# Will this change to a Trainium2 kernel pass its check?

The kernel runs 3 model parts in a row (aimv2, helium, llama1b) on the 8 cores of one Trainium2 chip. It is written with Tile and Bass and kept as a source tree under src/, which a build step joins into one file. The check builds it, runs it in the instruction-level simulator with the race detector on, and compares the outputs with a reference. The source before the change passes.

## The change

~~~diff
--- a/src/aimv2/config.py
+++ b/src/aimv2/config.py
@@ -1,13 +1,11 @@
 from src.common.dims import ALL8, CORES, P
 T, D, HIDDEN = 512, 1024, 2816
 TILES = T // P
-TOKENS = T // CORES
 KD = D // P
 HC = HIDDEN // CORES
 KH = -(-HC // P)
 EPS, SCALE, ROOT = 1e-05, 0.088388348, 32.0
 SHARDS = {
-    "aimv2_x": (ALL8, None),
     "aimv2_w_q": (None, ALL8),
     "aimv2_w_k": (None, ALL8),
     "aimv2_w_v": (None, ALL8),
--- a/src/aimv2/loads.py
+++ b/src/aimv2/loads.py
@@ -1,20 +1,23 @@
-from src.aimv2.config import HC, rows_of
-from src.common.dims import P
+import concourse.bass as bass
+from src.aimv2.config import HC, TILES, rows_of
+from src.common.dims import P, cols
 from src.common.stream import cut
 def tall(w):
     return w[:, :].rearrange("(k p) c -> p k c", p=P)
 def tokens(kit):
-    yield kit.arena("a.x")[:], kit.ins["aimv2_x"][:, :]
+    for t in range(TILES):
+        yield kit.arena("a.x", t)[:], kit.ins["aimv2_x"][cols(t), :]
 def projections(kit):
     for i, name in ((1, "aimv2_w_k"), (0, "aimv2_w_q"), (2, "aimv2_w_v")):
         yield kit.arena("a.w_qkv")[:, :, i, :], tall(kit.ins[name])
 def output(kit):
     yield kit.arena("a.w_o")[:], tall(kit.ins["aimv2_w_o"])
+    yield kit.arena("a.xr")[:], kit.ins["aimv2_x"][:, bass.ds(kit.core * P, P)].rearrange("(t p) c -> p t c", p=P)
 def hidden(kit):
     w = kit.arena("a.w_gu")
     for i, name in enumerate(("aimv2_w_gate", "aimv2_w_up")):
-        yield from cut(w[:, :, i, :], tall(kit.ins[name]), 1, 4)
+        yield from cut(w[:, :, i, :], tall(kit.ins[name]), 1, 2)
     w = kit.arena("a.w_d")
     for f in range(w.shape[1]):
-        yield from cut(w[: rows_of(f), f, :], kit.ins["aimv2_w_down"][f * P : min(HC, (f + 1) * P), :], 1, 2)
+        yield w[: rows_of(f), f, :], kit.ins["aimv2_w_down"][f * P : min(HC, (f + 1) * P), :]
 
--- a/src/aimv2/norm_in.py
+++ b/src/aimv2/norm_in.py
@@ -1,30 +1,21 @@
-from src.aimv2.config import D, EPS, KD, ROOT, TOKENS
+from src.aimv2.config import D, EPS, KD, ROOT
 from src.aimv2.plan import IN
 from src.common.columns import columns
 from src.common.dims import ALU, BF16, P, cols
-from src.common.exchange import GATHER, SCATTER
 from src.common.norm import inverse_root, square_sum
-from src.common.transpose import copy_out, flip
-def turn_raw(kit):
-    x, xT = kit.arena("a.x"), kit.arena("a.xT")
-    bank = kit.arena.bank(IN, [P, KD, TOKENS], BF16)
-    flip(kit, bank, [x[:, cols(k)] for k in range(KD)], rows=TOKENS)
-    copy_out(kit, xT[:], bank[:], "act")
-    kit.exchange.send(kit.arena("a.x_all")[:], xT[:], SCATTER)
-def squares(kit):
-    square_sum(kit, kit.arena("a.stats")[:, 0:1], kit.arena("a.x")[:], kit.arena("a.xn")[:], "act")
-def root(kit):
-    stats = kit.arena("a.stats")
+from src.common.transpose import flip
+def squares(kit, t):
+    square_sum(kit, kit.arena("a.stats", t)[:, 0:1], kit.arena("a.x", t)[:], kit.arena("a.xn", t)[:], "act")
+def root(kit, t):
+    stats = kit.arena("a.stats", t)
     inverse_root(kit, stats[:, 1:2], stats[:, 0:1], D, EPS)
-def scale(kit):
-    x, xn, stats = (kit.arena(n) for n in ("a.x", "a.xn", "a.stats"))
+def scale(kit, t):
+    x, xn, stats = (kit.arena(n, t) for n in ("a.x", "a.xn", "a.stats"))
     kit.nc.vector.tensor_scalar(xn[:], x[:], stats[:, 1:2], ROOT, ALU.mult, ALU.mult)
-def turn(kit, half):
-    n, xn, hT = KD // 2, kit.arena("a.xn"), kit.arena("a.hT")
-    tiles = slice(half * n, half * n + n)
-    bank = kit.arena.bank(IN, [P, n, TOKENS], BF16)
-    flip(kit, bank, [xn[:, cols(half * n + k)] for k in range(n)], rows=TOKENS)
-    gain = columns(kit, "aimv2_g_a")[:, tiles].unsqueeze(2).to_broadcast([P, n, TOKENS])
-    kit.nc.vector.tensor_tensor(hT[:, tiles], bank[:], gain, ALU.mult)
-    kit.exchange.send(kit.arena("a.h_all", half)[:], hT[:, tiles].rearrange("p k t -> p (k t)"), GATHER)
+def turn(kit, t):
+    xn, hT = kit.arena("a.xn", t), kit.arena("a.hT")
+    bank = kit.arena.bank(IN, [P, KD, P], BF16)
+    flip(kit, bank, [xn[:, cols(k)] for k in range(KD)])
+    gain = columns(kit, "aimv2_g_a").unsqueeze(2).to_broadcast([P, KD, P])
+    kit.nc.vector.tensor_tensor(hT[:, :, cols(t)], bank[:], gain, ALU.mult)
 
--- a/src/aimv2/outproj.py
+++ b/src/aimv2/outproj.py
@@ -1,4 +1,4 @@
-from src.aimv2.config import KD, TOKENS
+from src.aimv2.config import KD
 from src.aimv2.plan import OUT, SUMS
 from src.common.columns import column
 from src.common.dims import ACT, F32, P
@@ -7,10 +7,10 @@
 from src.common.message import send_squares
 from src.common.transpose import copy_out
 def project(kit, t):
-    arena, n = kit.arena, P // TOKENS
+    arena = kit.arena
     mix, w, msg = arena("a.mix_all", t), arena("a.w_o"), arena("a.x1_msg", t)
     bank = arena.bank(OUT, [P, P], F32)
-    pairs = [(kit.const.eye[:], arena("a.x_all")[:, t * n : t * n + n, :])]
+    pairs = [(arena("a.xr")[:, t, :], kit.const.eye[:])]
     accumulate(kit, bank[:], pairs + [(w[:, k, :], mix[:, k, :]) for k in range(KD)])
     kit.nc.scalar.activation(msg[:], bank[:], ACT.Copy, scale=column(kit, "aimv2_g_m"))
     kit.exchange.send(arena("a.x1_all", t)[:], msg[:], GATHER)
--- a/src/aimv2/plan.py
+++ b/src/aimv2/plan.py
@@ -1,9 +1,7 @@
-from src.aimv2.config import HC, KD, KH, T, TILES, TOKENS
+from src.aimv2.config import HC, KD, KH, T, TILES
 from src.common.arena import END, START, Buffer
 from src.common.dims import BF16, CORES, F32, P
 RECEIVED = [
-    Buffer("a.x_all", (CORES, TOKENS), BF16, START, "a.project"),
-    Buffer("a.h_all", (CORES, KD // 2 * TOKENS), BF16, START, "a.query_key a.values", 2, shared=True),
     Buffer("a.mix_all", (CORES, P), BF16, START, "a.project", TILES),
     Buffer("a.x1_all", (CORES, P), BF16, START, "a.up", TILES),
     Buffer("a.x1_sums", (2 * P,), BF16, START, "a.root_x1", TILES, rows=CORES),
@@ -12,18 +10,17 @@
     Buffer("a.y_sums", (2 * P,), BF16, START, END, TILES, rows=CORES),
 ]
 BUFFERS = RECEIVED + [
-    Buffer("a.x", (KD * P,), BF16, START, "a.scale a.turn_raw", rows=TOKENS),
-    Buffer("a.xn", (KD * P,), BF16, "a.squares", "a.turn", rows=TOKENS),
-    Buffer("a.stats", (2,), F32, "a.squares", "a.scale", rows=TOKENS),
-    Buffer("a.xT", (CORES, TOKENS), BF16, "a.turn_raw", END),
-    Buffer("a.hT", (KD, TOKENS), BF16, "a.turn", END),
+    Buffer("a.x", (KD * P,), BF16, START, "a.scale", TILES),
+    Buffer("a.xr", (TILES, P), BF16, START, "a.project"),
+    Buffer("a.stats", (2,), F32, "a.squares", "a.scale", TILES),
+    Buffer("a.xn", (KD * P,), BF16, "a.squares", "a.turn", TILES),
+    Buffer("a.hT", (KD, T), BF16, "a.turn", "a.query_key a.values"),
     Buffer("a.w_qkv", (KD, 3, P), BF16, START, "a.query_key a.values"),
     Buffer("a.w_o", (KD, P), BF16, START, "a.project"),
     Buffer("a.w_gu", (KD, 2, HC), BF16, START, "a.up"),
     Buffer("a.w_d", (KH, KD * P), BF16, START, "a.down"),
     Buffer("a.qT", (T,), BF16, "a.query_key", "a.scores"),
     Buffer("a.kT", (T,), BF16, "a.query_key", "a.scores"),
-    Buffer("a.vT", (T,), BF16, "a.values", "a.values"),
     Buffer("a.v", (TILES, P), BF16, "a.values", "a.mix"),
     Buffer("a.soft", (4,), F32, "a.scores", "a.norm", TILES),
     Buffer("a.p", (T,), BF16, "a.scores", "a.turn_p", TILES),
@@ -44,7 +41,7 @@
     Buffer("a.y_msg", (P,), BF16, "a.fold", END, TILES),
     Buffer("a.y_rows", (CORES, P), BF16, "a.rows", END, TILES),
 ]
-IN, QK, V, VT = (0, 1), (3, 4), (5, 2), (6, 7)
+IN, QK, V = (0, 1), (3, 4), (5, 2)
 SCORE, PT, MIX = (6, 7), (0, 1), (5, 2)
 OUT, SUMS = (0, 1), (7,)
 GATE, UP, HIDT, DOWN = (3, 4), (5, 6), (7,), (0, 1)
--- a/src/aimv2/qkv.py
+++ b/src/aimv2/qkv.py
@@ -1,25 +1,19 @@
-from src.aimv2.config import KD, T, TILES, TOKENS
-from src.aimv2.plan import QK, VT, V
-from src.common.dims import BF16, CORES, F32, P, cols
+from src.aimv2.config import KD, T, TILES
+from src.aimv2.plan import QK, V
+from src.common.dims import F32, P, cols
 from src.common.matmul import accumulate
-from src.common.transpose import copy_out, flip
+from src.common.transpose import copy_out
 QUERY, KEY, VALUE = 0, 1, 2
 HALF = T // 2
-def channels_first(kit, which, half, ring):
-    arena = kit.arena
-    w, senders, n = arena("a.w_qkv"), cols(half, CORES // 2), KD // 2
-    h = [arena("a.h_all", i)[:, senders].rearrange("p r (k t) -> p r k t", t=TOKENS) for i in range(2)]
-    bank = arena.bank(ring, [P, HALF], F32)
-    accumulate(kit, bank[:], [(w[:, k, which, :], h[k // n][:, :, k % n, :]) for k in range(KD)])
-    return bank
 def query_key(kit, which, half):
-    bank = channels_first(kit, which, half, QK)
-    copy_out(kit, kit.arena("a.kT" if which else "a.qT")[:, cols(half, HALF)], bank[:], "act")
+    arena, part = kit.arena, cols(half, HALF)
+    w, hT, bank = arena("a.w_qkv"), arena("a.hT"), arena.bank(QK, [P, HALF], F32)
+    accumulate(kit, bank[:], [(w[:, k, which, :], hT[:, k, part]) for k in range(KD)])
+    copy_out(kit, arena("a.kT" if which else "a.qT")[:, part], bank[:], "act")
 def values(kit, half):
-    bank = channels_first(kit, VALUE, half, V)
-    vT, n = kit.arena("a.vT"), TILES // 2
-    copy_out(kit, vT[:, cols(half, HALF)], bank[:], "act")
-    turned = kit.arena.bank(VT, [P, n, P], BF16)
-    flip(kit, turned, [vT[:, cols(half * n + i)] for i in range(n)])
-    copy_out(kit, kit.arena("a.v")[:, half * n : half * n + n, :], turned[:], "dve")
+    arena, n = kit.arena, TILES // 2
+    w, hT, bank = arena("a.w_qkv"), arena("a.hT"), arena.bank(V, [P, n, P], F32)
+    for i in range(n):
+        accumulate(kit, bank[:, i, :], [(hT[:, k, cols(half * n + i)], w[:, k, VALUE, :]) for k in range(KD)])
+    copy_out(kit, arena("a.v")[:, half * n : half * n + n, :], bank[:], "act")
 
--- a/src/chunks.py
+++ b/src/chunks.py
@@ -1,14 +1,14 @@
 CHUNKS = (
-    ("a.tokens", 1),
+    ("a.tokens", 4),
     ("a.projections", 3),
-    ("a.output", 1),
-    ("a.hidden", 14),
-    ("h.projections", 18),
-    ("h.output", 8),
-    ("l.keys", 8),
-    ("l.projections", 12),
-    ("l.values", 8),
-    ("l.output", 8),
+    ("a.output", 2),
+    ("a.hidden", 7),
+    ("h.projections", 10),
+    ("h.output", 4),
+    ("l.keys", 4),
+    ("l.projections", 6),
+    ("l.values", 4),
+    ("l.output", 4),
 )
 def loads(name):
     at = 0
--- a/src/common/columns.py
+++ b/src/common/columns.py
@@ -1,32 +1,35 @@
 from src.common.arena import END, START, Buffer
 from src.common.dims import BF16, F32, P
-NAMES = (("aimv2_g_a", 8), ("aimv2_g_m", 1), ("helium_g_a", 16), ("llama1b_g_a", 16), ("llama1b_cos", 1), ("llama1b_sin", 1))
-TOTAL = sum(n for _, n in NAMES)
-BUFFERS = [
-    Buffer("g.rows", (P,), BF16, START, "g.turn", rows=TOTAL),
-    Buffer("g.columns", (TOTAL,), F32, "g.turn", END),
-]
-def load(kit):
-    rows, at = kit.arena("g.rows"), 0
-    for name, n in NAMES:
+GROUPS = (
+    (("aimv2_g_a", 8),),
+    (("aimv2_g_m", 1), ("helium_g_a", 16), ("llama1b_g_a", 16), ("llama1b_cos", 1), ("llama1b_sin", 1)),
+)
+TOTALS = [sum(n for _, n in group) for group in GROUPS]
+BUFFERS = [Buffer(f"g.rows{i}", (P,), BF16, START, "g.turn", rows=n) for i, n in enumerate(TOTALS)]
+BUFFERS += [Buffer(f"g.columns{i}", (n,), F32, "g.turn", END) for i, n in enumerate(TOTALS)]
+def load(kit, group):
+    rows, at, queue = kit.arena(f"g.rows{group}"), 0, kit.nc.scalar if group else kit.nc.sync
+    for name, n in GROUPS[group]:
         values = kit.ins[name]
         if len(values.shape) == 1:
-            kit.nc.scalar.dma_start(rows[at : at + n, :], values[:].rearrange("(k p) -> k p", p=P))
+            queue.dma_start(rows[at : at + n, :], values[:].rearrange("(k p) -> k p", p=P))
         else:
             width = values.shape[1]
             many = values[0:1, :].unsqueeze(1).to_broadcast([1, P // width, width])
-            kit.nc.scalar.dma_start(rows[at : at + 1, :].rearrange("o (r w) -> o r w", w=width), many)
+            queue.dma_start(rows[at : at + 1, :].rearrange("o (r w) -> o r w", w=width), many)
         at += n
-def turn(kit, ring):
-    bank = kit.arena.bank(ring, [P, TOTAL], BF16)
-    kit.nc.tensor.transpose(bank[:], kit.arena("g.rows")[:], kit.const.eye[:TOTAL, :TOTAL])
-    kit.nc.vector.tensor_copy(kit.arena("g.columns")[:], bank[:])
+def turn(kit, group, ring):
+    n = TOTALS[group]
+    bank = kit.arena.bank(ring, [P, n], BF16)
+    kit.nc.tensor.transpose(bank[:], kit.arena(f"g.rows{group}")[:], kit.const.eye[:n, :n])
+    kit.nc.vector.tensor_copy(kit.arena(f"g.columns{group}")[:], bank[:])
 def columns(kit, name):
-    at = 0
-    for other, n in NAMES:
-        if other == name:
-            return kit.arena("g.columns")[:, at : at + n]
-        at += n
+    for i, group in enumerate(GROUPS):
+        at = 0
+        for other, n in group:
+            if other == name:
+                return kit.arena(f"g.columns{i}")[:, at : at + n]
+            at += n
     raise KeyError(name)
 def column(kit, name, k=0):
     return columns(kit, name)[:, k : k + 1]
--- a/src/helium/loads.py
+++ b/src/helium/loads.py
@@ -6,13 +6,13 @@
     n = kit.ins[name].shape[1]
     return kit.arena("h.w_raw")[:, :, at : at + n], kit.ins[name][:, :].rearrange("(k p) c -> p k c", p=P)
 def projections(kit):
-    yield from cut(*weight(kit, "helium_w_q", 0), 1, 8)
-    yield from cut(*weight(kit, "helium_w_k", HEADS * E), 1, 4)
-    yield from cut(*weight(kit, "helium_w_v", HEADS * E + E), 1, 4)
+    yield from cut(*weight(kit, "helium_w_q", 0), 1, 4)
+    yield from cut(*weight(kit, "helium_w_k", HEADS * E), 1, 2)
+    yield from cut(*weight(kit, "helium_w_v", HEADS * E + E), 1, 2)
     for i, name in enumerate(("helium_cos", "helium_sin")):
         yield kit.arena("h.angles")[:, i], kit.ins[name][:, :].rearrange("(t p) e -> p t e", p=P)
 def output(kit):
     for half in range(2):
         w = kit.ins["helium_w_o"][:, bass.ds(kit.core * P + half * Y, P)]
-        yield from cut(kit.arena("h.w_o")[:, :, half, :], w.rearrange("(k p) c -> p k c", p=P), 1, 4)
+        yield from cut(kit.arena("h.w_o")[:, :, half, :], w.rearrange("(k p) c -> p k c", p=P), 1, 2)
 
--- a/src/llama1b/loads.py
+++ b/src/llama1b/loads.py
@@ -7,14 +7,14 @@
     return cache(kit, "l.v", "llama1b_v_past")
 def cache(kit, buffer, name):
     past = kit.ins[name][:, :, :, :].rearrange("b o (p j) e -> p (b o) (j e)", j=KEYS)
-    return cut(kit.arena(buffer)[:].rearrange("p b j e -> p b (j e)"), past, 1, 8)
+    return cut(kit.arena(buffer)[:].rearrange("p b j e -> p b (j e)"), past, 1, 4)
 def projections(kit):
     w, at = kit.arena("l.w"), 0
     for name in ("llama1b_w_q", "llama1b_w_v", "llama1b_w_k"):
         n = kit.ins[name].shape[1]
-        yield from cut(w[:, :, at : at + n], kit.ins[name][:, :].rearrange("(k p) c -> p k c", p=P), 1, n // 32)
+        yield from cut(w[:, :, at : at + n], kit.ins[name][:, :].rearrange("(k p) c -> p k c", p=P), 1, max(1, n // 64))
         at += n
 def output(kit):
     for g in range(2):
-        yield from cut(kit.arena("l.w_o")[:, g, :], kit.ins["llama1b_w_o"][cols(g), :], 1, 4)
+        yield from cut(kit.arena("l.w_o")[:, g, :], kit.ins["llama1b_w_o"][cols(g), :], 1, 2)
 
--- a/src/order.py
+++ b/src/order.py
@@ -1,34 +1,36 @@
 ORDER = [
-    ("columns",), ("load", 4, False), ("load", 1), ("a.squares",), ("core",), ("a.root",), ("g.turn",), ("a.scale",),
-    ("load", 1), ("a.turn", 0), ("a.turn", 1), ("a.turn_raw",), ("warm", 10), ("consts",), ("warm", 7), ("load", 7),
-    ("a.query_key", 0, 1), ("load", 3), ("a.query_key", 1, 1), ("load", 5), ("a.query_key", 1, 0), ("a.scores", 3),
-    ("load", 1), ("a.scores", 2), ("a.norm", 2), ("load", 1), ("a.query_key", 0, 0), ("load", 2), ("a.values", 0),
-    ("load", 2), ("a.turn_p", 2, "act"), ("load", 5), ("a.norm", 3), ("load", 1), ("a.scores", 0), ("a.scores", 1),
-    ("a.values", 1), ("a.norm", 1), ("a.norm", 0), ("a.mix", 2), ("a.turn_p", 1, "dve"), ("a.mix", 1),
-    ("a.turn_p", 0, "dve"), ("a.turn_p", 3, "dve"), ("load", 1), ("a.mix", 3), ("a.mix", 0), ("h.fold", 1),
-    ("warm", 5), ("h.fold", 2), ("a.project", 2), ("a.sums_x1", 2), ("h.fold", 0), ("h.fold", 3), ("a.project", 1),
-    ("load", 1), ("a.sums_x1", 1), ("a.project", 3), ("a.sums_x1", 3), ("h.fold", 4), ("a.project", 0), ("h.fold", 6),
-    ("a.up", 2), ("load", 2), ("a.root_x1", 2), ("h.fold", 7), ("load", 3), ("a.gate", 2), ("a.root_x1", 1),
-    ("load", 1), ("a.gate", 1), ("load", 2), ("a.activate", 2), ("load", 3), ("a.root_x1", 3), ("load", 1),
-    ("a.activate", 1), ("load", 1), ("a.up", 1), ("load", 1), ("a.sums_x1", 0), ("a.gate", 3), ("load", 1),
-    ("a.finish", 1), ("a.finish", 2), ("load", 1), ("a.turn_hid", 1), ("a.activate", 3), ("a.up", 3),
-    ("a.turn_hid", 2), ("a.finish", 3), ("load", 2), ("a.down", 1), ("a.turn_hid", 3), ("a.down", 2), ("a.down", 3),
-    ("h.fold", 5), ("l.turn_keys", 5, "act"), ("load", 2), ("a.gate", 0), ("a.fold", 1), ("a.root_x1", 0),
-    ("a.sums_y", 1), ("a.fold", 2), ("l.turn_keys", 7, "act"), ("a.sums_y", 2), ("a.activate", 0), ("a.up", 0),
-    ("load", 4), ("a.fold", 3), ("h.root", 0), ("load", 2), ("h.multiply", 0), ("h.multiply", 1), ("a.finish", 0),
-    ("h.rotate", 0), ("load", 1), ("h.turn", 0), ("load", 1), ("a.sums_y", 3), ("load", 1), ("h.scores", 0, 0),
-    ("h.scores", 0, 1), ("l.turn_keys", 6, "dve"), ("h.norm", 0, 0), ("h.norm", 0, 1), ("h.root", 1),
-    ("h.turn_p", 0, 0, "act"), ("h.turn_p", 0, 1, "dve"), ("load", 1), ("l.turn_keys", 4, "act"), ("h.mix", 0),
-    ("h.multiply", 2), ("h.send_mix", 0), ("h.rotate", 1), ("a.turn_hid", 0), ("h.turn", 1), ("load", 1),
-    ("h.root", 2), ("l.turn_keys", 1, "dve"), ("load", 1), ("h.scores", 1, 0), ("l.turn_keys", 0, "act"),
-    ("h.norm", 1, 0), ("load", 4), ("l.collect",), ("l.turn_keys", 2, "act"), ("h.rotate", 2), ("a.down", 0),
-    ("h.turn_p", 1, 0, "act"), ("h.scores", 1, 1), ("h.norm", 1, 1), ("load", 1), ("h.turn", 2), ("l.prepare",),
-    ("h.project", 0), ("h.turn_p", 1, 1, "dve"), ("h.scores", 2, 0), ("load", 1), ("h.send", 0), ("h.scores", 2, 1),
-    ("load", 1), ("l.root",), ("h.mix", 1), ("h.norm", 2, 1), ("load", 2), ("l.multiply",), ("h.send_mix", 1),
-    ("h.norm", 2, 0), ("l.scale",), ("l.turn_keys", 3, "act"), ("l.rotate",), ("h.turn_p", 2, 0, "dve"),
-    ("h.write", 0), ("l.spread",), ("a.fold", 0), ("load", 2), ("h.turn_p", 2, 1, "dve"), ("l.score",), ("h.mix", 2),
-    ("load", 2), ("h.send_mix", 2), ("load", 1), ("l.softmax",), ("h.project", 1), ("l.turn",), ("h.send", 1),
-    ("l.own",), ("a.rows", 1, "dve"), ("l.mix",), ("a.rows", 2, "dve"), ("l.project",), ("h.project", 2),
-    ("a.rows", 3, "dve"), ("a.rows", 0, "act"), ("h.send", 2), ("h.write", 1), ("h.write", 2), ("l.add_up",),
+    ("load", 1, False), ("columns", 1), ("load", 1, False), ("a.squares", 0), ("core",), ("a.root", 0), ("warm", 3),
+    ("load", 2, False), ("columns", 0), ("a.squares", 1), ("load", 3, False), ("a.root", 1), ("a.scale", 0),
+    ("load", 2), ("a.squares", 2), ("a.scale", 1), ("load", 1), ("a.squares", 3), ("a.root", 2), ("g.turn", 0),
+    ("load", 1), ("a.turn", 0), ("load", 1), ("a.scale", 2), ("load", 2), ("a.root", 3), ("a.turn", 1), ("warm", 8),
+    ("load", 1), ("a.scale", 3), ("a.turn", 2), ("a.turn", 3), ("a.query_key", 1, 0), ("load", 1),
+    ("a.query_key", 0, 0), ("a.query_key", 1, 1), ("load", 1), ("a.scores", 1), ("load", 1), ("a.norm", 1),
+    ("a.query_key", 0, 1), ("load", 1), ("a.scores", 0), ("a.scores", 2), ("a.turn_p", 1, "act"), ("g.turn", 1),
+    ("a.norm", 2), ("a.values", 1), ("load", 2), ("a.norm", 0), ("a.values", 0), ("load", 1), ("consts",),
+    ("a.turn_p", 2, "dve"), ("a.mix", 1), ("a.turn_p", 0, "act"), ("a.mix", 2), ("a.scores", 3), ("a.norm", 3),
+    ("a.mix", 0), ("a.turn_p", 3, "act"), ("load", 1), ("a.mix", 3), ("a.project", 1), ("a.sums_x1", 1),
+    ("a.project", 2), ("a.sums_x1", 2), ("load", 3), ("a.project", 0), ("a.sums_x1", 0), ("a.project", 3),
+    ("a.root_x1", 1), ("load", 2), ("a.gate", 1), ("h.fold", 6), ("a.activate", 1), ("a.sums_x1", 3), ("a.up", 1),
+    ("a.finish", 1), ("a.gate", 2), ("h.fold", 5), ("a.turn_hid", 1), ("load", 1), ("a.root_x1", 2), ("load", 2),
+    ("h.fold", 1), ("a.down", 1), ("a.activate", 2), ("h.fold", 4), ("a.up", 2), ("a.up", 0), ("h.fold", 2),
+    ("load", 1), ("a.root_x1", 3), ("load", 1), ("a.gate", 3), ("a.finish", 2), ("h.fold", 7), ("load", 1),
+    ("a.activate", 3), ("a.up", 3), ("load", 1), ("a.turn_hid", 2), ("a.fold", 1), ("a.root_x1", 0), ("a.finish", 3),
+    ("a.sums_y", 1), ("h.fold", 0), ("h.fold", 3), ("a.down", 2), ("a.turn_hid", 3), ("a.gate", 0), ("a.activate", 0),
+    ("a.down", 3), ("h.root", 0), ("h.multiply", 0), ("a.finish", 0), ("l.turn_keys", 0, "act"),
+    ("l.turn_keys", 6, "act"), ("h.rotate", 0), ("load", 1), ("a.fold", 2), ("a.turn_hid", 0), ("h.turn", 0),
+    ("l.turn_keys", 5, "act"), ("load", 1), ("a.sums_y", 2), ("h.scores", 0, 0), ("h.scores", 0, 1), ("a.fold", 3),
+    ("h.norm", 0, 0), ("h.turn_p", 0, 0, "dve"), ("a.sums_y", 3), ("h.norm", 0, 1), ("a.down", 0),
+    ("h.turn_p", 0, 1, "dve"), ("l.turn_keys", 7, "dve"), ("l.turn_keys", 4, "act"), ("h.mix", 0), ("h.send_mix", 0),
+    ("h.root", 1), ("h.multiply", 1), ("h.root", 2), ("h.rotate", 1), ("h.multiply", 2), ("load", 1), ("h.rotate", 2),
+    ("load", 1), ("a.rows", 2, "act"), ("l.collect",), ("a.fold", 0), ("l.turn_keys", 3, "dve"), ("h.turn", 1),
+    ("l.turn_keys", 1, "act"), ("load", 1), ("h.scores", 1, 0), ("h.scores", 1, 1), ("h.norm", 1, 1), ("load", 1),
+    ("h.turn", 2), ("l.prepare",), ("h.project", 0), ("h.norm", 1, 0), ("load", 1), ("h.turn_p", 1, 1, "act"),
+    ("load", 1), ("h.scores", 2, 1), ("l.root",), ("load", 1), ("l.multiply",), ("l.scale",), ("load", 1),
+    ("h.turn_p", 1, 0, "act"), ("l.turn_keys", 2, "act"), ("l.rotate",), ("h.mix", 1), ("h.norm", 2, 1),
+    ("h.send", 0), ("load", 1), ("h.send_mix", 1), ("l.spread",), ("h.scores", 2, 0), ("h.turn_p", 2, 1, "dve"),
+    ("l.score",), ("h.norm", 2, 0), ("load", 1), ("h.turn_p", 2, 0, "act"), ("h.write", 0), ("h.mix", 2),
+    ("l.softmax",), ("h.send_mix", 2), ("a.rows", 3, "act"), ("load", 1), ("l.turn",), ("l.own",), ("l.mix",),
+    ("h.project", 1), ("l.project",), ("h.send", 1), ("h.project", 2), ("h.write", 1), ("a.rows", 0, "dve"),
+    ("h.send", 2), ("a.rows", 1, "dve"), ("h.write", 2), ("l.add_up",), ("warm", 3),
 ]
 
--- a/src/steps.py
+++ b/src/steps.py
@@ -33,12 +33,11 @@
 ]
 STEPS = {
     "load": lambda kit, *args: kit.stream.load(*args),
-    "columns": lambda kit: columns.load(kit),
+    "columns": columns.load,
     "core": lambda kit: setattr(kit, "core", kit.nc.sync.partition_id()),
     "warm": warm.warm,
     "consts": lambda kit: kit.const.rest(),
-    "g.turn": lambda kit: columns.turn(kit, IN),
-    "a.turn_raw": a_in.turn_raw,
+    "g.turn": lambda kit, group: columns.turn(kit, group, IN),
     "a.squares": a_in.squares,
     "a.root": a_in.root,
     "a.scale": a_in.scale,
~~~

## Review

The change rewrites src/aimv2/plan.py: new lifetimes for a.x, a.xr and a.hT, and the bank ring VT is dropped. How does the arena place a Buffer from its birth and death steps, and how does arena.bank hand out PSUM banks?

~~~text
$ cat -n src/common/arena.py | sed -n '1,80p'
1	from typing import NamedTuple
2	from src.common.dims import BANK, P, PSUM, SIZE
3	LIMIT = 190 * 1024
4	START, END = "start", "end"
5	class Buffer(NamedTuple):
6	    name: str
7	    shape: tuple
8	    dtype: object
9	    born: str
10	    dies: str
11	    count: int = 1
12	    rows: int = P
13	    shared: bool = False
14	    @property
15	    def bytes(self):
16	        n = SIZE[self.dtype]
17	        for d in self.shape:
18	            n *= d
19	        return -(-n // 32) * 32
20	    def life(self, index, order):
21	        def places(steps):
22	            if steps in (START, END):
23	                return [-1 if steps == START else len(order)]
24	            if steps.startswith("load:"):
25	                return loading(*map(int, steps.split(":")[1:]), order)
26	            every = self.count == 1 or self.shared
27	            mine = [i for i, s in enumerate(order) if s[0] in steps.split() and (every or s[1] == index)]
28	            assert mine, f"{self.name}: no step {steps} {index}"
29	            return mine
30	        return min(places(self.born)), max(places(self.dies))
31	def loading(first, end, order):
32	    places, done = [], 0
33	    for i, step in enumerate(order):
34	        if step[0] == "load":
35	            if done < end and done + step[1] > first:
36	                places.append(i)
37	            done += step[1]
38	    return places
39	def lay_out(buffers, order):
40	    placed, offsets = [], {}
41	    todo = [(b, i, *b.life(i, order)) for b in buffers for i in range(b.count)]
42	    todo.sort(key=lambda x: (x[2] - x[3], -x[0].bytes))
43	    for b, i, lo, hi in todo:
44	        assert lo <= hi, (b.name, i)
45	        start = 0
46	        for s, e in sorted((s, e) for s, e, l, h in placed if l <= hi and lo <= h):
47	            if start + b.bytes <= s:
48	                break
49	            start = max(start, e)
50	        placed.append((start, start + b.bytes, lo, hi))
51	        offsets[b.name, i] = start
52	    return offsets, max(e for _, e, _, _ in placed)
53	class Arena:
54	    def __init__(self, tc, stack, buffers, order):
55	        names = [b.name for b in buffers]
56	        assert len(set(names)) == len(names), "two buffers share a name"
57	        self.buffers = {b.name: b for b in buffers}
58	        self.offsets, top = lay_out(buffers, order)
59	        assert top <= LIMIT, f"the plan needs {top} bytes of SBUF"
60	        self.sbuf = stack.enter_context(tc.tile_pool(name="arena", bufs=1))
61	        self.psum = stack.enter_context(tc.tile_pool(name="banks", bufs=1, space=PSUM))
62	        self.tiles, self.turn = {}, {}
63	    def __call__(self, name, index=0):
64	        if (name, index) not in self.tiles:
65	            b = self.buffers[name]
66	            assert index < b.count, (name, index)
67	            label = name.replace(".", "_") + f"_{index}"
68	            self.tiles[name, index] = self.sbuf.tile([b.rows, *b.shape], b.dtype, name=label, offset=self.offsets[name, index])
69	        return self.tiles[name, index]
70	    def all_of(self, name):
71	        return [self(name, i) for i in range(self.buffers[name].count)]
72	    def bank(self, ring, shape, dtype):
73	        turn = self.turn[ring] = self.turn.get(ring, -1) + 1
74	        index = ring[turn % len(ring)]
75	        return self.psum.tile(list(shape), dtype, name=f"bank{index}", offset=index * BANK)
~~~

Lines 20-52 and 72-75 of src/common/arena.py answer it: a Buffer lives from its first born step to its last dies step in ORDER, lay_out may give its bytes to a buffer with a disjoint life, and arena.bank takes the banks of a ring in turn. The new ORDER has a.gate 0 after a.up 0, while the plan ends a.x1_all and a.w_gu at a.up. Which other lives does src/aimv2/plan.py set around those steps?

~~~text
$ cat -n src/aimv2/plan.py | sed -n '1,60p'
1	from src.aimv2.config import HC, KD, KH, T, TILES, TOKENS
2	from src.common.arena import END, START, Buffer
3	from src.common.dims import BF16, CORES, F32, P
4	RECEIVED = [
5	    Buffer("a.x_all", (CORES, TOKENS), BF16, START, "a.project"),
6	    Buffer("a.h_all", (CORES, KD // 2 * TOKENS), BF16, START, "a.query_key a.values", 2, shared=True),
7	    Buffer("a.mix_all", (CORES, P), BF16, START, "a.project", TILES),
8	    Buffer("a.x1_all", (CORES, P), BF16, START, "a.up", TILES),
9	    Buffer("a.x1_sums", (2 * P,), BF16, START, "a.root_x1", TILES, rows=CORES),
10	    Buffer("a.part_all", (CORES, P), BF16, START, "a.fold", TILES),
11	    Buffer("a.y_all", (CORES, P), BF16, START, END, TILES),
12	    Buffer("a.y_sums", (2 * P,), BF16, START, END, TILES, rows=CORES),
13	]
14	BUFFERS = RECEIVED + [
15	    Buffer("a.x", (KD * P,), BF16, START, "a.scale a.turn_raw", rows=TOKENS),
16	    Buffer("a.xn", (KD * P,), BF16, "a.squares", "a.turn", rows=TOKENS),
17	    Buffer("a.stats", (2,), F32, "a.squares", "a.scale", rows=TOKENS),
18	    Buffer("a.xT", (CORES, TOKENS), BF16, "a.turn_raw", END),
19	    Buffer("a.hT", (KD, TOKENS), BF16, "a.turn", END),
20	    Buffer("a.w_qkv", (KD, 3, P), BF16, START, "a.query_key a.values"),
21	    Buffer("a.w_o", (KD, P), BF16, START, "a.project"),
22	    Buffer("a.w_gu", (KD, 2, HC), BF16, START, "a.up"),
23	    Buffer("a.w_d", (KH, KD * P), BF16, START, "a.down"),
24	    Buffer("a.qT", (T,), BF16, "a.query_key", "a.scores"),
25	    Buffer("a.kT", (T,), BF16, "a.query_key", "a.scores"),
26	    Buffer("a.vT", (T,), BF16, "a.values", "a.values"),
27	    Buffer("a.v", (TILES, P), BF16, "a.values", "a.mix"),
28	    Buffer("a.soft", (4,), F32, "a.scores", "a.norm", TILES),
29	    Buffer("a.p", (T,), BF16, "a.scores", "a.turn_p", TILES),
30	    Buffer("a.pT", (TILES, P), BF16, "a.turn_p", "a.mix", TILES),
31	    Buffer("a.mix", (P,), BF16, "a.mix", END, TILES),
32	    Buffer("a.x1", (P,), F32, "a.project", "a.fold", TILES),
33	    Buffer("a.x1_msg", (P,), BF16, "a.project", END, TILES),
34	    Buffer("a.sq", (P,), BF16, "a.project", "a.sums_x1", TILES),
35	    Buffer("a.sums", (2 * P,), BF16, "a.sums_x1", END, TILES, rows=1),
36	    Buffer("a.sq_y", (P,), BF16, "a.fold", "a.sums_y a.fold", TILES, shared=True),
37	    Buffer("a.sums2", (2 * P,), BF16, "a.sums_y", END, TILES, rows=1, shared=True),
38	    Buffer("a.rms", (3,), F32, "a.root_x1", "a.finish", TILES),
39	    Buffer("a.tanh", (HC,), F32, "a.activate", "a.activate", TILES),
40	    Buffer("a.gate", (HC,), F32, "a.activate", "a.finish", TILES),
41	    Buffer("a.hid", (HC,), BF16, "a.finish", "a.turn_hid", TILES),
42	    Buffer("a.hidT", (KH, P), BF16, "a.turn_hid", "a.down", TILES),
43	    Buffer("a.part", (CORES, P), BF16, "a.down", END, TILES),
44	    Buffer("a.y_msg", (P,), BF16, "a.fold", END, TILES),
45	    Buffer("a.y_rows", (CORES, P), BF16, "a.rows", END, TILES),
46	]
47	IN, QK, V, VT = (0, 1), (3, 4), (5, 2), (6, 7)
48	SCORE, PT, MIX = (6, 7), (0, 1), (5, 2)
49	OUT, SUMS = (0, 1), (7,)
50	GATE, UP, HIDT, DOWN = (3, 4), (5, 6), (7,), (0, 1)
51	FOLD, ROWS = (2,), (0, 1)
~~~

Which function reads a.x1_all and a.w_gu, and does the one behind a.gate read them after a.up?

~~~text
$ grep -rnE 'a\.x1_all|a\.w_gu|def gate|def up|"a\.(gate|up)"' src
src/aimv2/plan.py:8:    Buffer("a.x1_all", (CORES, P), BF16, START, "a.up", TILES),
src/aimv2/plan.py:22:    Buffer("a.w_gu", (KD, 2, HC), BF16, START, "a.up"),
src/aimv2/plan.py:40:    Buffer("a.gate", (HC,), F32, "a.activate", "a.finish", TILES),
src/aimv2/outproj.py:16:    kit.exchange.send(arena("a.x1_all", t)[:], msg[:], GATHER)
src/aimv2/ffn.py:12:    x, w, bank = arena("a.x1_all", t), arena("a.w_gu"), arena.bank(ring, [P, HC], F32)
src/aimv2/ffn.py:15:def gate(kit, t):
src/aimv2/ffn.py:17:def up(kit, t):
src/aimv2/ffn.py:24:    tanh, lin = arena("a.tanh", t), arena("a.gate", t)
src/aimv2/ffn.py:29:    kit.nc.vector.scalar_tensor_tensor(kit.arena("a.hid", t)[:], kit.arena("a.gate", t)[:], square, u[:], ALU.mult, ALU.mult)
src/aimv2/loads.py:14:    w = kit.arena("a.w_gu")
src/order.py:11:    ("a.up", 2), ("load", 2), ("a.root_x1", 2), ("h.fold", 7), ("load", 3), ("a.gate", 2), ("a.root_x1", 1),
src/order.py:12:    ("load", 1), ("a.gate", 1), ("load", 2), ("a.activate", 2), ("load", 3), ("a.root_x1", 3), ("load", 1),
src/order.py:13:    ("a.activate", 1), ("load", 1), ("a.up", 1), ("load", 1), ("a.sums_x1", 0), ("a.gate", 3), ("load", 1),
src/order.py:14:    ("a.finish", 1), ("a.finish", 2), ("load", 1), ("a.turn_hid", 1), ("a.activate", 3), ("a.up", 3),
src/order.py:16:    ("h.fold", 5), ("l.turn_keys", 5, "act"), ("load", 2), ("a.gate", 0), ("a.fold", 1), ("a.root_x1", 0),
src/order.py:17:    ("a.sums_y", 1), ("a.fold", 2), ("l.turn_keys", 7, "act"), ("a.sums_y", 2), ("a.activate", 0), ("a.up", 0),
src/steps.py:55:    "a.gate": a_ffn.gate,
src/steps.py:56:    "a.up": a_ffn.up,
~~~

Yes: src/aimv2/ffn.py:12 takes both a.x1_all and a.w_gu in the lines before gate and up. What do gate, up, activate and finish at lines 1-60 read and write?

~~~text
$ cat -n src/aimv2/ffn.py | sed -n '1,60p'
1	from src.aimv2.config import D, EPS, HC, KD, KH, ROOT, rows_of
2	from src.aimv2.plan import DOWN, GATE, HIDT, SUMS, UP
3	from src.common.dims import ACT, ALU, BF16, F32, P, cols
4	from src.common.exchange import SCATTER
5	from src.common.matmul import accumulate
6	from src.common.message import root_of_squares
7	from src.common.transpose import copy_out
8	def root(kit, t):
9	    root_of_squares(kit, kit.arena("a.rms", t)[:, 0:1], kit.arena("a.x1_sums", t), SUMS, D, EPS)
10	def multiply(kit, t, which, ring):
11	    arena = kit.arena
12	    x, w, bank = arena("a.x1_all", t), arena("a.w_gu"), arena.bank(ring, [P, HC], F32)
13	    accumulate(kit, bank[:], [(x[:, k, :], w[:, k, which, :]) for k in range(KD)])
14	    return bank
15	def gate(kit, t):
16	    kit.notes["gate", t] = multiply(kit, t, 0, GATE)
17	def up(kit, t):
18	    kit.notes["up", t] = multiply(kit, t, 1, UP)
19	def activate(kit, t):
20	    arena, nc, rms = kit.arena, kit.nc, kit.arena("a.rms", t)
21	    half, square, g = rms[:, 1:2], rms[:, 2:3], kit.notes["gate", t]
22	    nc.vector.tensor_scalar(half, rms[:, 0:1], ROOT / 2, None, ALU.mult)
23	    nc.vector.tensor_scalar(square, half, half, 2.0, ALU.mult, ALU.mult)
24	    tanh, lin = arena("a.tanh", t), arena("a.gate", t)
25	    nc.scalar.activation(tanh[:], g[:], ACT.Tanh, scale=half)
26	    nc.vector.scalar_tensor_tensor(lin[:], tanh[:], 1.0, g[:], ALU.add, ALU.mult)
27	def finish(kit, t):
28	    square, u = kit.arena("a.rms", t)[:, 2:3], kit.notes["up", t]
29	    kit.nc.vector.scalar_tensor_tensor(kit.arena("a.hid", t)[:], kit.arena("a.gate", t)[:], square, u[:], ALU.mult, ALU.mult)
30	def turn_hid(kit, t):
31	    hid, hidT = kit.arena("a.hid", t), kit.arena("a.hidT", t)
32	    bank = kit.arena.bank(HIDT, [P, KH, P], BF16)
33	    for f in range(KH):
34	        n = rows_of(f)
35	        kit.nc.tensor.transpose(bank[:n, f, :], hid[:, f * P : f * P + n], kit.const.eye[:])
36	    full = HC // P
37	    copy_out(kit, hidT[:, :full, :], bank[:, :full, :], "dve")
38	    copy_out(kit, hidT[: rows_of(full), full, :], bank[: rows_of(full), full, :], "act")
39	def down(kit, t):
40	    arena = kit.arena
41	    hidT, w, part = arena("a.hidT", t), arena("a.w_d"), arena("a.part", t)
42	    for half in range(2):
43	        out = arena.bank(DOWN, [P, D // 2], F32)
44	        pairs = [(hidT[: rows_of(f), f, :], w[: rows_of(f), f, cols(half, D // 2)]) for f in range(KH)]
45	        accumulate(kit, out[:], pairs)
46	        copy_out(kit, part[:, half * 4 : half * 4 + 4, :], out[:].rearrange("p (r c) -> p r c", c=P), "act" if half else "dve")
47	    kit.exchange.send(arena("a.part_all", t)[:], part[:], SCATTER)
~~~

The plan at src/aimv2/plan.py:47-51 puts UP on banks 5 and 6 and GATE on 3 and 4. Which buffers and which PSUM rings do the other models declare?

~~~text
$ grep -rnE '^    Buffer\("[hlgc]\.|Buffer\(f|^[A-Z_, ]+ = \(|^BUFFERS|loads\("' src
src/main.py:16:BUFFERS = consts.BUFFERS + warm.BUFFERS + columns.BUFFERS + a_plan.BUFFERS + h_plan.BUFFERS + l_plan.BUFFERS
src/aimv2/plan.py:14:BUFFERS = RECEIVED + [
src/aimv2/plan.py:47:IN, QK, V, VT = (0, 1), (3, 4), (5, 2), (6, 7)
src/aimv2/plan.py:48:SCORE, PT, MIX = (6, 7), (0, 1), (5, 2)
src/aimv2/plan.py:49:OUT, SUMS = (0, 1), (7,)
src/aimv2/plan.py:50:GATE, UP, HIDT, DOWN = (3, 4), (5, 6), (7,), (0, 1)
src/aimv2/plan.py:51:FOLD, ROWS = (2,), (0, 1)
src/common/warm.py:4:BUFFERS = [Buffer("c.nothing", (N,), BF16, START, END)]
src/common/warm.py:5:RING = (7,)
src/common/consts.py:4:ZEROED = ("eye", "causal", "pairs", "turn64", "lower", "upper")
src/common/consts.py:5:BUFFERS = [
src/common/consts.py:6:    Buffer("c.eye", (P,), BF16, START, END),
src/common/consts.py:7:    Buffer("c.ones", (P,), BF16, START, END),
src/common/consts.py:8:    Buffer("c.ones32", (P,), F32, START, END, rows=16),
src/common/consts.py:9:    Buffer("c.minus_half", (16,), F32, START, END),
src/common/consts.py:10:    Buffer("c.causal", (P,), BF16, START, END),
src/common/consts.py:11:    Buffer("c.pairs", (8, 16), BF16, START, END),
src/common/consts.py:12:    Buffer("c.turn64", (P,), BF16, START, END),
src/common/consts.py:13:    Buffer("c.lower", (P,), BF16, START, END),
src/common/consts.py:14:    Buffer("c.upper", (P,), BF16, START, END),
src/common/columns.py:3:NAMES = (("aimv2_g_a", 8), ("aimv2_g_m", 1), ("helium_g_a", 16), ("llama1b_g_a", 16), ("llama1b_cos", 1), ("llama1b_sin", 1))
src/common/columns.py:5:BUFFERS = [
src/common/columns.py:6:    Buffer("g.rows", (P,), BF16, START, "g.turn", rows=TOTAL),
src/common/columns.py:7:    Buffer("g.columns", (TOTAL,), F32, "g.turn", END),
src/chunks.py:1:CHUNKS = (
src/build.py:14:NAME = (SRC / "NAME").read_text().strip()
src/build.py:15:FUNCS = (ast.FunctionDef, ast.AsyncFunctionDef, ast.Lambda)
src/build.py:16:COMPS = (ast.ListComp, ast.SetComp, ast.DictComp, ast.GeneratorExp)
src/llama1b/config.py:5:PARTS = (HEADS + 2) * E // P
src/llama1b/plan.py:6:    Buffer("l.x_all", (CORES, 2, B), BF16, START, END),
src/llama1b/plan.py:7:    Buffer("l.part_all", (CORES, KD * B), BF16, START, END),
src/llama1b/plan.py:9:AT_HOME = ("l.part_all",)
src/llama1b/plan.py:10:BUFFERS = RECEIVED + [
src/llama1b/plan.py:11:    Buffer("l.w", (KD, PARTS * P), BF16, loads("l.projections"), "l.multiply"),
src/llama1b/plan.py:12:    Buffer("l.w_o", (2, D), BF16, loads("l.output"), "l.project"),
src/llama1b/plan.py:13:    Buffer("l.k", (B, KEYS, E), BF16, loads("l.keys"), "l.turn_keys"),
src/llama1b/plan.py:14:    Buffer("l.v", (B, KEYS, E), BF16, loads("l.values"), "l.mix"),
src/llama1b/plan.py:15:    Buffer("l.kT", (PAIRS, PAST), BF16, "l.turn_keys", "l.score"),
src/llama1b/plan.py:16:    Buffer("l.x", (2, B), BF16, "l.collect", END),
src/llama1b/plan.py:17:    Buffer("l.sq", (CORES, 2, B), BF16, "l.prepare", "l.root"),
(89 lines in all)
~~~

Lines 53-75 of src/common/arena.py take tiles from a Tile pool with an explicit offset keyword. In the Tile library, which lines handle the offset, the release of a tile and overlap with an earlier tile?

~~~text
$ grep -rnE 'offset=|overlap|released|def release|def tile\(|use after|stale' lib/concourse
(library or docs, not printed)
~~~

Lines 10-18 of src/aimv2/ffn.py show gate and up both reading a.x1_all and a.w_gu. The library search pointed to tile_rust.pyi lines 111, 174 and 220, which decide nothing alone. What buffers of helium have lives that can begin after a.up 3, and which steps end them?

~~~text
$ grep -rnE 'Buffer\("(h|l)\..*(loads|a\.|h\.fold|turn_keys|START|h\.root|h\.multiply)|^[A-Z][A-Z_, 0-9]* = .*\(|^[A-Z]+ = [0-9]' src/helium
src/helium/config.py:3:Y = 1024
src/helium/config.py:5:E = 128
src/helium/config.py:6:QKV = (HEADS + 2) * E
src/helium/config.py:8:FEW, EVERY = 16, slice(1, 32, 2)
src/helium/plan.py:6:    Buffer("h.mix_all", (CORES, HEADS, P), BF16, START, "h.project", TILES),
src/helium/plan.py:7:    Buffer("h.few_all", (CORES, HEADS * FEW), BF16, START, "l.collect"),
src/helium/plan.py:8:    Buffer("h.y_all", (CORES, 2, P), BF16, START, END, TILES),
src/helium/plan.py:10:AT_HOME = ("h.y_all",)
src/helium/plan.py:12:    Buffer("h.w_raw", (2 * KD, QKV), BF16, loads("h.projections"), "h.fold"),
src/helium/plan.py:13:    Buffer("h.w", (KD, QKV), BF16, "h.fold", "h.multiply"),
src/helium/plan.py:14:    Buffer("h.w_part", (QKV,), F32, "h.fold", "h.fold", 2, shared=True),
src/helium/plan.py:15:    Buffer("h.w_o", (KO, 2, P), BF16, loads("h.output"), "h.project l.collect"),
src/helium/plan.py:16:    Buffer("h.angles", (2, TILES, E // 2), BF16, START, "h.rotate"),
src/helium/plan.py:17:    Buffer("h.rms", (2,), F32, "h.root", "h.rotate", TILES),
src/helium/plan.py:31:QKV_RING, TURN, SUMS = (3, 4), (5,), (7,)
src/helium/plan.py:32:SCORE, PT, MIX = (6, 7), (2, 5), (0,)
src/helium/plan.py:33:OUT = (1,)
~~~

Those lines gave helium's loaded and received buffers, a few others and its rings; llama was outside the searched path. By the diff, the chunks before l.projections sum to 4+3+2+7+10+4+4 = 34, and src/llama1b/plan.py:11 ties l.w to that load. What sizes and lives does that plan give l.w and its neighbours, and which rings does it use?

~~~text
$ cat -n src/llama1b/plan.py | sed -n '1,60p'
1	from src.chunks import loads
2	from src.common.arena import END, START, Buffer
3	from src.common.dims import BF16, CORES, F32, P
4	from src.llama1b.config import B, D, E, HEADS, KD, KEYS, PAIRS, PARTS, PAST, ROWS
5	RECEIVED = [
6	    Buffer("l.x_all", (CORES, 2, B), BF16, START, END),
7	    Buffer("l.part_all", (CORES, KD * B), BF16, START, END),
8	]
9	AT_HOME = ("l.part_all",)
10	BUFFERS = RECEIVED + [
11	    Buffer("l.w", (KD, PARTS * P), BF16, loads("l.projections"), "l.multiply"),
12	    Buffer("l.w_o", (2, D), BF16, loads("l.output"), "l.project"),
13	    Buffer("l.k", (B, KEYS, E), BF16, loads("l.keys"), "l.turn_keys"),
14	    Buffer("l.v", (B, KEYS, E), BF16, loads("l.values"), "l.mix"),
15	    Buffer("l.kT", (PAIRS, PAST), BF16, "l.turn_keys", "l.score"),
16	    Buffer("l.x", (2, B), BF16, "l.collect", END),
17	    Buffer("l.sq", (CORES, 2, B), BF16, "l.prepare", "l.root"),
18	    Buffer("l.xg", (CORES, 2, B), BF16, "l.prepare", "l.multiply"),
19	    Buffer("l.rms", (1,), F32, "l.root", "l.root", rows=B),
20	    Buffer("l.diagonal", (B,), F32, "l.root", "l.scale", rows=B),
21	    Buffer("l.scale", (B,), F32, "l.scale", "l.scale"),
22	    Buffer("l.qkv", (PARTS, B), BF16, "l.scale", "l.own l.rotate"),
23	    Buffer("l.prod", (PARTS, B), F32, "l.rotate", "l.rotate"),
24	    Buffer("l.qk", (PARTS, B), BF16, "l.rotate", "l.spread"),
25	    Buffer("l.q_pairs", (PAIRS, B, HEADS), BF16, "l.spread", "l.score"),
26	    Buffer("l.k_pairs", (PAIRS,), BF16, "l.spread", "l.score"),
27	    Buffer("l.soft", (6,), F32, "l.softmax", "l.softmax", rows=ROWS),
28	    Buffer("l.p", (PAST,), BF16, "l.softmax", "l.turn", rows=ROWS),
29	    Buffer("l.p_new", (1,), BF16, "l.softmax", "l.own", rows=ROWS),
30	    Buffer("l.pT", (KEYS, ROWS), BF16, "l.turn", "l.mix"),
31	    Buffer("l.own", (B, HEADS), F32, "l.own", "l.mix", rows=E),
32	    Buffer("l.mixT", (2, B), BF16, "l.mix", "l.project"),
33	    Buffer("l.part", (KD, B), BF16, "l.project", END),
34	    Buffer("l.yT", (KD, B), BF16, "l.add_up", END),
35	    Buffer("l.y", (D,), BF16, "l.add_up", END, rows=B),
36	]
37	CACHE = (2, 7)
38	X, QKV, TURN, SPREAD, SCALE_RING = (5,), (3,), (4,), (5,), (2,)
39	SCORE, NEW, PT, MIX = (6,), (7,), (2,), (5,)
40	OUT, SUM, Y = (3,), (4,), (6, 7)
~~~

The helium search printed no buffer after h.rms (src/helium/plan.py:17), so those later lives are not shown. What are all buffers, sizes and lives in this plan, so that the first-fit offsets of lay_out around a.w_gu can be worked out?

~~~text
$ cat -n src/helium/plan.py | sed -n '1,34p'
1	from src.chunks import loads
2	from src.common.arena import END, START, Buffer
3	from src.common.dims import BF16, CORES, F32, P
4	from src.helium.config import E, FEW, HEADS, KD, KO, QKV, TILES
5	RECEIVED = [
6	    Buffer("h.mix_all", (CORES, HEADS, P), BF16, START, "h.project", TILES),
7	    Buffer("h.few_all", (CORES, HEADS * FEW), BF16, START, "l.collect"),
8	    Buffer("h.y_all", (CORES, 2, P), BF16, START, END, TILES),
9	]
10	AT_HOME = ("h.y_all",)
11	BUFFERS = RECEIVED + [
12	    Buffer("h.w_raw", (2 * KD, QKV), BF16, loads("h.projections"), "h.fold"),
13	    Buffer("h.w", (KD, QKV), BF16, "h.fold", "h.multiply"),
14	    Buffer("h.w_part", (QKV,), F32, "h.fold", "h.fold", 2, shared=True),
15	    Buffer("h.w_o", (KO, 2, P), BF16, loads("h.output"), "h.project l.collect"),
16	    Buffer("h.angles", (2, TILES, E // 2), BF16, START, "h.rotate"),
17	    Buffer("h.rms", (2,), F32, "h.root", "h.rotate", TILES),
18	    Buffer("h.turn", (2, E // 2), F32, "h.rotate", "h.rotate", TILES),
19	    Buffer("h.prod", (4, HEADS + 1, E // 2), F32, "h.rotate", "h.rotate", TILES),
20	    Buffer("h.qk", (HEADS + 1, E), BF16, "h.rotate", "h.turn", TILES),
21	    Buffer("h.qT", (HEADS, P), BF16, "h.turn", "h.scores", TILES),
22	    Buffer("h.kT", (TILES, P), BF16, "h.turn", "h.scores"),
23	    Buffer("h.v", (TILES, E), BF16, "h.rotate", "h.mix"),
24	    Buffer("h.soft", (HEADS, 4), F32, "h.scores", "h.norm", TILES),
25	    Buffer("h.p", (HEADS, TILES * P), BF16, "h.scores", "h.turn_p", TILES),
26	    Buffer("h.pT", (HEADS, TILES, P), BF16, "h.turn_p", "h.mix", TILES),
27	    Buffer("h.mix", (HEADS, P), BF16, "h.send_mix", END, TILES),
28	    Buffer("h.few", (HEADS, FEW), BF16, "h.mix", END),
29	    Buffer("h.y", (2, P), BF16, "h.project", END, TILES),
30	]
31	QKV_RING, TURN, SUMS = (3, 4), (5,), (7,)
32	SCORE, PT, MIX = (6, 7), (2, 5), (0,)
33	OUT = (1,)
~~~

The pages on Tile may tell what happens when a pool tile with an explicit offset covers bytes of an older tile which is read later in program order. Which page and lines speak of release, offset and overlap?

~~~text
$ grep -rnE 'offset=|overlapping|[Rr]eleased? (tile|by|when)|after (it|its) .*release|older tile' docs
(library or docs, not printed)
~~~

The grep over docs pointed to 02-tile.md lines 48 to 65 on tile offsets. Lives are taken as given in src/llama1b/plan.py:11 and src/helium/plan.py:12. What happens to a read of an older tile after an overlapping newer tile has been written: an added wait, a refused build, or a read of another tensor's bytes?

~~~text
$ cat -n docs/trainium-docs/programming-models/02-tile.md | sed -n '44,68p'
(library or docs, not printed)
~~~

The page on Tile answers: the newer tile's first write gets a wait for the older tile's last use, so the late a.gate 0 could stall a load but not be overwritten; a loop of waits stays possible. src/steps.py's load step goes through kit.stream. Which engines issue load chunks, and what does False select?

~~~text
$ cat -n src/common/stream.py | sed -n '1,60p'
1	from src.common.order import wait_for
2	def cut(out, in_, axis, pieces):
3	    n = out.shape[axis] // pieces
4	    assert n * pieces == out.shape[axis] == in_.shape[axis], (out.shape, in_.shape)
5	    for i in range(pieces):
6	        part = (slice(None),) * axis + (slice(i * n, i * n + n),)
7	        yield out[part], in_[part]
8	class Stream:
9	    def __init__(self, kit, lists):
10	        self.kit = kit
11	        self.chunks = (pair for each in lists for pair in each(kit))
12	    def load(self, count, gated=True):
13	        for _ in range(count):
14	            out, in_ = next(self.chunks)
15	            dma = self.kit.nc.sync.dma_start(out, in_)
16	            if gated and self.kit.last_matmul is not None:
17	                wait_for(self.kit.tc, dma, self.kit.last_matmul)
18	    def finish(self):
19	        assert next(self.chunks, None) is None, "the order leaves loads out"
~~~

src/common/stream.py:15 puts load chunks on nc.sync, and that file alone shows no loop through loads; exchange and a.fold were not read. By lay_out, a.w_gu (life -1 to 100) likely lies on a.y_msg 1 (life 103 to 207), placed just before it on a.part_all 1. Does a.fold 1 then wait for a.gate 0, the last reader of a.w_gu?

## Verdict

1. The change reorders ORDER. a.up 3 (step 100, counting from 0) is now the last a.up, and a.gate 0 (step 111) follows a.fold 1 (103) and a.sums_y 1 (106). Before, a.up 0 came after a.gate 0.
2. src/aimv2/ffn.py:12-13 reads a.w_gu in gate too, but src/aimv2/plan.py:22 ends its life at a.up. Before, the last a.up covered each gate; now a.gate 0 lies outside.
3. src/common/arena.py:42-51 places longer lives first. a.part_all 1 (-1 to 103, length 104, 2048 bytes) precedes a.y_msg 1 (103 to 207, length 104, 256 bytes), which is stacked on it. a.w_gu (-1 to 100, length 101) conflicts with a.part_all 1, not a.y_msg 1, so both likely start at one offset.
4. Tile makes the first write of a.y_msg 1 wait for the last use of a.w_gu, a.gate 0 on PE.
5. Ahead of a.gate 0 on PE stand a.sums_y 1, likely needing a.sq_y 1 from a.fold 1, and a.turn_hid 3, needing a.hid 3 from the vector engine (ffn.py:29). If a.fold runs on the vector or scalar engine, a cycle closes. Its lines were not read; this weighs most.
6. src/common/stream.py:15 issues loads on sync; l.w may also wait for a.gate 0, harmless alone. The 48 load counts add up. The exchange's semaphores stay open, weighed lower.

Forecast: deadlock.

## The check

~~~text
tile_stack_aimv2_helium_llama1b.py: 45 modules, 1179 lines
E   concourse.bass_interp.DeadlockException: Deadlock detected!
E   Tile a_tanh_3_733 (needed by I-735, InstActivation from src/aimv2/ffn.py:25) is waiting for a slot of tag 'offset=86784 bytes=1408 bufs=1 align_bytes=32' of pool 'arena' (bufs=1); live tiles on the bytes of that tag's free slots: a_x1_all_0_135.
E   Tile bank7_771 (needed by I-772, InstMatmult from src/common/matmul.py:4) is waiting for a slot of tag 'offset=14336 bytes=2048 bufs=1 align_bytes=32' of pool 'banks' (bufs=1); all of that tag's slots are held by bank7_749.
E   If the tiles on a line above must be live at the same time, raise bufs= for their tag or give some of them another tag.
E   If tiles on the same bytes must be live at the same time, give one of them other bytes, for example with offset= or a larger ring window.
Core 0 deadlocked waiting for tile slot a_tanh_3_733 (space=SB, bytes=180224, tag=Some("offset=86784 bytes=1408 bufs=1 align_bytes=32_arena_95")) in I-735
Core 0 deadlocked waiting for tile slot bank7_771 (space=PSUM, bytes=262144, tag=Some("offset=14336 bytes=2048 bufs=1 align_bytes=32_banks_98")) in I-772
(cores stuck: [0]; every core's waits and its program are in check.log)
1 failed
~~~

## Finding the cause

The run says yes to a loop through a.gate 0, though by another pair than forecast: a_tanh_3 waits for bytes that a_x1_all_0 holds, and bank7 is held. The a.w_gu and a.y_msg 1 pair was not named. Does ending both lives at the later of a.gate and a.up let the build order everything?

The build stops on the scalar engine's activation at src/aimv2/ffn.py:25: tile a_tanh_3 at offset 86784 waits for bytes that a_x1_all_0 still holds. src/aimv2/plan.py ends a.x1_all at a.up, so lay_out frees index 0 after step 90 (a.up 0) and may give its bytes to a.tanh 3, born and ended at step 99 (a.activate 3). But a.gate 0, at step 111, reads the tile too (ffn.py:12-13). On PE, turn_hid 3 and other steps stand ahead of it; they need bank 7 and values that likely lie behind the stalled activation, which closes the loop. The new ORDER set it off by moving a.gate 0 behind a.up 0. a.w_gu has the same short life, ending at a.up 3 (step 100).

~~~diff
--- a/src/aimv2/plan.py
+++ b/src/aimv2/plan.py
@@ -3,7 +3,7 @@
 from src.common.dims import BF16, CORES, F32, P
 RECEIVED = [
     Buffer("a.mix_all", (CORES, P), BF16, START, "a.project", TILES),
-    Buffer("a.x1_all", (CORES, P), BF16, START, "a.up", TILES),
+    Buffer("a.x1_all", (CORES, P), BF16, START, "a.gate a.up", TILES),
     Buffer("a.x1_sums", (2 * P,), BF16, START, "a.root_x1", TILES, rows=CORES),
     Buffer("a.part_all", (CORES, P), BF16, START, "a.fold", TILES),
     Buffer("a.y_all", (CORES, P), BF16, START, END, TILES),
@@ -17,7 +17,7 @@
     Buffer("a.hT", (KD, T), BF16, "a.turn", "a.query_key a.values"),
     Buffer("a.w_qkv", (KD, 3, P), BF16, START, "a.query_key a.values"),
     Buffer("a.w_o", (KD, P), BF16, START, "a.project"),
-    Buffer("a.w_gu", (KD, 2, HC), BF16, START, "a.up"),
+    Buffer("a.w_gu", (KD, 2, HC), BF16, START, "a.gate a.up"),
     Buffer("a.w_d", (KH, KD * P), BF16, START, "a.down"),
     Buffer("a.qT", (T,), BF16, "a.query_key", "a.scores"),
     Buffer("a.kT", (T,), BF16, "a.query_key", "a.scores"),
~~~

The build likely orders all tiles, since a.x1_all 0 and a.w_gu now keep their bytes through a.gate 0 at step 111 and a.tanh 3 lies elsewhere. The run on 8 cores likely passes. The exchange was not read, so a semaphore fault there stays possible.

~~~text
tile_stack_aimv2_helium_llama1b.py: 45 modules, 1179 lines
Relative error of output 0 in the simulator: 3.845e-03
Relative error of output 1 in the simulator: 5.935e-03
Relative error of output 2 in the simulator: 7.259e-03
1 passed
~~~

The fix was run again with one part left out at a time (lines of the changed kernel):
- src/aimv2/plan.py:6: needed; without it: E   concourse.bass_interp.DeadlockException: Deadlock detected!
- src/aimv2/plan.py:20: needed; without it: E   concourse.bass_interp.DeadlockException: Deadlock detected!

## Why

src/aimv2/ffn.py:12-13 reads a.x1_all and a.w_gu in gate and up, but src/aimv2/plan.py ended both lives at a.up. The new ORDER puts a.gate 0 after a.up 0 and a.up 3, so lay_out could give these bytes away before that read. Tile's scheduler stopped the build: a_tanh_3 waited for bytes held by a_x1_all_0, and bank7_771 for a slot held by bank7_749. With both lives ended at "a.gate a.up" the check passed; with either one of the two lines left out it deadlocked. The runs do not isolate the loop's other links, nor the tile that met a.w_gu. To carry away: lives ended at a.up passed in the old order, even with a.gate 2 after a.up 2, deadlocked in the new one, and the new order held once both lives also covered a.gate.

Read before the verdict: src/common/arena.py:1-80, src/aimv2/plan.py:1-60, src/aimv2/ffn.py:1-60, src/llama1b/plan.py:1-60, src/helium/plan.py:1-34, docs/trainium-docs/programming-models/02-tile.md:44-68, src/common/stream.py:1-60.
